# Will this change to a Trainium2 kernel pass its check?

The kernel runs 4 model parts in a row (aimv2, gmlpb, mamba370, rnnt) on the 8 cores of one Trainium2 chip. It is written with Tile and Bass and kept as a source tree under src/, which a build step joins into one file. The check builds it, runs it in the instruction-level simulator with the race detector on, and compares the outputs with a reference. The source before the change passes.

## The change

~~~diff
--- a/src/aimv2/attention.py
+++ b/src/aimv2/attention.py
@@ -95,6 +95,8 @@
         engines = ((nc.vector, k.dve), (nc.scalar, k.act))
         banks = k.bank[4:8]
         counts = [offset.product(k, i, bank) for i, bank in enumerate(banks)]
+        k.pe.hold(nc.sync, counts[3])
+        k.stream.issue("wzv")
         turned = [turn.copy(*at) for at in engines * 2]
         added = [offset.product_out(k, i, bank, counts[i], *engines[i % 2]) for i, bank in enumerate(banks)]
         for lane, c in turned[0:2]:
--- a/src/aimv2/dense.py
+++ b/src/aimv2/dense.py
@@ -13,8 +13,8 @@
     nc = k.nc
     with section(k, "aimv2_dense"):
         own, turn = Own(k), Turn(k)
+        k.stream.issue("wout0")
         rows = constants(k, k.io[0])
-        k.stream.issue("wout0")
         own.last_sums()
         own.sums(0)
         own.last_root()
@@ -51,7 +51,7 @@
         counts = [first_sums(k, 0, bank, cols=cols, late=(gate_up.GROUPS[-1][0], ready[-1])) for bank, cols in pieces]
         sums = gate_up.later(k, 0, (k.bank[1], k.bank[2]))
         ready = dense_in.norm_in(k, [(lambda i=i, p=p: first_out(k, 0, *p, counts[i]), p[1]) for i, p in enumerate(pieces)], k.bank[4])
-        k.stream.issue("down11")
+        k.stream.issue("down10")
         nc.scalar.preload_act_table_set(GELU)
         left = gate_up.later_out(k, 0, (k.bank[1], k.bank[2]), sums)
         k.io[0].hold(nc.tensor, rows)
@@ -66,6 +66,8 @@
         banks = [k.bank[b] for b in (3, 6, 7)]
         k.act.hold(nc.tensor, done[0])
         counts = dense_in.first_half(k, banks)
+        k.pe.hold(nc.sync, counts[-1])
+        k.stream.issue("down11")
         k.act.hold(nc.tensor, done[2])
         turn.tiles(k.bank[0:2], 2)
         sums = gate_up.later(k, 1, (k.bank[2], k.bank[4]))
--- a/src/common/outputs.py
+++ b/src/common/outputs.py
@@ -27,7 +27,7 @@
         return gather(k, ("y1_all", 768, 512, _tokens(k["y1"], ABC)), ("y0_all", 768, 1024, _tokens(k["y0_0"], ABC)))
 def store_early(k, y1, y0):
     mark = k.nc.dram_tensor("mark", [1, 16], BF16)
-    with k.tc.issue_after(k.nc.sync.dma_start(out=mark[:, :], in_=k["recv5_1"][0:1, 0, 0:16]).ins):
+    with k.tc.issue_after(k.nc.sync.dma_start(out=mark[:, :], in_=k["recvb_1"][0:1, 0, 0, 0:16]).ins):
         store(k, k.outs[1], y1[:])
         store(k, k.outs[0][0:768, :], y0[:])
 def late(k, after):
--- a/src/mamba370/own.py
+++ b/src/mamba370/own.py
@@ -18,29 +18,28 @@
     view, c = flip(k, bank, k["y1"][0:AB, :], AB, 4)
     k.pe.hold(k.nc.scalar, c)
     return k.act(k.nc.scalar.copy(k["y1T"][:], view))
-def gains(k, tiles, engine, lane):
-    k.stream.ready(engine, *sorted({f"mwo{t // 8}" for t in tiles}))
-    for t in tiles:
-        w, g = k[f"mwo{t // 8}"][:, t % 8], column(k, "mamba370_g_o", 16)[:, t:t + 1]
-        last = engine.activation(w, w, ACT.Copy, scale=g) if engine is k.nc.scalar else engine.tensor_scalar(w, w, g, None, ALU.mult)
-    return lane, lane(last)
-def squares(k):
-    nc, (m0, m1) = k.nc, (k[f"recv5_{f}"] for f in range(2))
-    first = k.act(nc.scalar.activation(k["sq"][:, 0], m0[:], ACT.Square))
-    return first, k.dve(nc.vector.tensor_tensor(k["sq"][:, 1], m1[:], m1[:], ALU.mult))
-def scale(k, squared, bank):
-    for f, lane in enumerate((k.act, k.dve)):
-        lane.hold(k.nc.tensor, squared[f])
+def gained(k):
+    nc, out = k.nc, []
+    for f in range(2):
+        m = k[f"recv5_{f}"]
+        c = k.dve(nc.vector.tensor_tensor(k["mg"][:, f], m[:], k["gfull"][:, f], ALU.mult))
+        out.append((c, k.act(nc.scalar.activation(k["sq"][:, f], m[:], ACT.Square))))
+    return out
+def scale(k, ready, bank):
+    for f in range(2):
+        k.act.hold(k.nc.tensor, ready[f][1])
         for c in range(CORES):
             last = mm(k, bank[:, 0:AB], k["ones"][:], k["sq"][:, f, c, :], f == c == 0, f == 1 and c == CORES - 1)
     return rstd(k, k["mrs"][:], bank[:, 0:AB], [(k.pe, k.pe(last))], 1 / INNER)
-def w_out(k, bank):
+def w_out(k, ready, bank):
     out = _tiles(bank)
+    k.stream.ready(k.nc.tensor, "mwo0", "mwo1")
     for f in range(2):
+        k.dve.hold(k.nc.tensor, ready[f][0])
         for c in range(CORES):
             for t in range(4):
                 tile = 2 * c + f
-                last = mm(k, out[:, t], k[f"mwo{tile // 8}"][:, tile % 8, 128 * t:128 * t + 128], k[f"recv5_{f}"][:, c, :], f == c == t == 0, f == 1 and c == 7)
+                last = mm(k, out[:, t], k[f"mwo{tile // 8}"][:, tile % 8, 128 * t:128 * t + 128], k["mg"][:, f, c, :], f == c == t == 0, f == 1 and c == 7)
         if f:
             k.pe(last)
         yield
--- a/src/mamba370/partial.py
+++ b/src/mamba370/partial.py
@@ -1,15 +1,19 @@
 from src.common.dims import ALU
 from src.common.vectors import column
-BANKS = ((3, "F0"), (6, "X3"), (4, "F1"), (1, "Uz1"))
+BANKS = ((3, "F0"), (0, "behind"), (2, "Uz0"), (7, "vd"))
 class Partial:
     def __init__(self, k, s):
         self.k, self.s = k, s
     def gain(self):
-        k, nc = self.k, self.k.nc
-        k.stream.ready(nc.vector, "mwos")
+        k, g = self.k, self.k.nc.gpsimd
+        self.s.need(g, "dt")
         for f in range(2):
-            last = nc.vector.tensor_scalar(k["mwos"][:, f], k["mwos"][:, f], column(k, "own_g_o", 2)[:, f:f + 1], None, ALU.mult)
-        self.s.mark("wo", k.dve, last)
+            cols = column(k, "mamba370_g_o", 16).rearrange("p (c f) -> p f c", f=2)[:, f]
+            g.tensor_copy(k["gfull"][:, f], cols.unsqueeze(2).to_broadcast([128, 8, 64]))
+        k.stream.ready(g, "mwos")
+        for f in range(2):
+            last = g.tensor_scalar(k["mwos"][:, f], k["mwos"][:, f], column(k, "own_g_o", 2)[:, f:f + 1], None, ALU.mult)
+        self.s.mark("wo", k.pool, last)
     def product(self, t):
         k, s, nc = self.k, self.s, self.k.nc
         number, reader = BANKS[t]
--- a/src/mamba370/plan.py
+++ b/src/mamba370/plan.py
@@ -40,6 +40,8 @@
     "sendb_1": (W + 2048, [128, CORES, 2, AB], BF16),
     "recvb_0": (RECV, [128, CORES, 2, AB], BF16),
     "recvb_1": (RECV + 2048, [128, CORES, 2, AB], BF16),
+    "gfull": (W + 20480, [128, 2, CORES, AB], BF16),
+    "mg": (W + 24576, [128, 2, CORES, AB], BF16),
     "sq": (W + 26624, [128, 2, CORES, AB], BF16),
     "y2": (W + 22528, [AB, DIM], BF16),
     "y1T": (W + 19712, [128, 4, AB], BF16),
--- a/src/mamba370/sequence.py
+++ b/src/mamba370/sequence.py
@@ -1,7 +1,7 @@
 from src.common.lanes import Steps
 from src.common.pe import warm
 from src.common.section import behind, finished, section
-from src.mamba370 import link, own, steps
+from src.mamba370 import link, steps
 from src.mamba370.mix import Mix
 from src.mamba370.partial import Partial
 from src.mamba370.project import Project, in_order
@@ -19,6 +19,7 @@
         rows = biases(k, k.io[0])
         p.dense("3", bank[1])
         steps.sizes(k, s, bank[7])
+        part.gain()
         p.evac("3", *dve)
         p.dense("2", bank[2])
         steps.logs(k, s, bank[7])
@@ -86,14 +87,12 @@
         mix.join(3)
         mix.product(3)
         mix.finish(1)
-        part.gain()
-        gained = [own.gains(k, tiles, *engine) for tiles, engine in ((range(0, 5), dve), (range(10, 14), act))]
         for t in range(4):
             part.product(t)
             part.out(t, *(act if t % 2 else dve))
-        gained += [own.gains(k, tiles, *engine) for tiles, engine in ((range(5, 10), dve), (range(14, 16), act))]
-        for h in range(2):
-            finished(k, f"mwo{h}", *gained)
+        for b, name in ((1, "Uz1"), (4, "F1"), (5, "X2"), (6, "X3")):
+            finished(k, f"bank{b}", s.at[name])
+        finished(k, ["dtap", "dskip"], s.at["K1"])
         finished(k, "pre", s.at["C0"])
         finished(k, "u", s.at["K1"])
         finished(k, [f"th{n}" for n in range(4)], s.at["Uz0"])
--- a/src/rnnt/last.py
+++ b/src/rnnt/last.py
@@ -14,10 +14,10 @@
         drive.biases(k, state)
         first_n = loop.early(k, state)
         padded = k.pool(nc.gpsimd.memset(k["trC"][:], 0.0))
-        squared = own.squares(k)
-        product = Feed(own.w_out(k, k.bank[2]))
+        gained = own.gained(k)
+        product = Feed(own.w_out(k, gained, k.bank[2]))
         product.take()
-        scale = own.scale(k, squared, k.bank[3])
+        scale = own.scale(k, gained, k.bank[3])
         product.drain()
         nc.scalar.preload_act_table_set(SIGMOID)
         ready = own.add(k, scale, k.bank[2], k.pe.n, "y2T0")
--- a/src/schedule.py
+++ b/src/schedule.py
@@ -11,7 +11,7 @@
 from src.rnnt.last import last
 from src.rnnt import loads as rnnt_loads
 LOADS = [*gmlpb_loads.POSITION, *aimv2_loads.FIRST, mamba_loads.W_IN[0], gmlpb_loads.W_OUT[0], *mamba_loads.W_IN[1:], *aimv2_loads.DOWN[0],
-         *gmlpb_loads.W_IN, *aimv2_loads.DOWN[1][:2], gmlpb_loads.W_OUT[1], aimv2_loads.DOWN[1][2], *mamba_loads.W_OUT, *rnnt_loads.GATES[2:],
+         *gmlpb_loads.W_IN, *aimv2_loads.DOWN[1][:2], gmlpb_loads.W_OUT[1], aimv2_loads.DOWN[1][2], mamba_loads.W_OUT[2], *mamba_loads.W_OUT[:2], *rnnt_loads.GATES[2:],
          *rnnt_loads.GATES[:2], *rnnt_loads.DENSE]
 SLOT = [*range(14), 1,
         0, 14, 2, 3,
@@ -19,7 +19,7 @@
         7, 0, 2,
         8, 9,
         10, 11,
-        13, 12, 0,
+        0, 13, 12,
         2, 7, 1, 14,
         10, 3, 4, 8, 0]
 def run(k):
~~~

## Review

The change loads mwos before mwo0 and mwo1, moves the o-gains and PSUM banks, and adds the tiles gfull and mg. How do the lines of src/mamba370/sequence.py order banks and stream issues?

~~~text
$ cat -n src/mamba370/sequence.py | sed -n '1,80p'
1	from src.common.lanes import Steps
2	from src.common.pe import warm
3	from src.common.section import behind, finished, section
4	from src.mamba370 import link, own, steps
5	from src.mamba370.mix import Mix
6	from src.mamba370.partial import Partial
7	from src.mamba370.project import Project, in_order
8	from src.rnnt.loads import biases
9	EXP = "exp_and_others"
10	def sequence(k):
11	    nc, bank = k.nc, k.bank
12	    act, dve = (nc.scalar, k.act), (nc.vector, k.dve)
13	    with section(k, "mamba_sequence"):
14	        s = Steps(k)
15	        p, mix, part = Project(k, s), Mix(k, s, bank[5:7]), Partial(k, s)
16	        in_order(k, s)
17	        s.need(nc.sync, "in4")
18	        k.stream.issue("rin1")
19	        rows = biases(k, k.io[0])
20	        p.dense("3", bank[1])
21	        steps.sizes(k, s, bank[7])
22	        p.evac("3", *dve)
23	        p.dense("2", bank[2])
24	        steps.logs(k, s, bank[7])
25	        nc.scalar.preload_act_table_set(EXP)
26	        p.dense("0", bank[0])
27	        p.evac("2", *dve)
28	        steps.softplus(k, s)
29	        steps.run(k, s, bank[7])
30	        p.dense("1", bank[1], "E3")
31	        p.evac("0", *act)
32	        steps.parts(k, s, bank[7])
33	        steps.rows(k, s, bank[7])
34	        p.evac("1", *act)
35	        p.conv("2", bank[3])
36	        steps.rows_out(k, s, bank[7])
37	        p.conv("3", bank[4])
38	        p.tanh("2")
39	        mix.spread(0)
40	        p.silu("2")
41	        mix.spread(1)
42	        p.tanh("3")
43	        mix.cut(0)
44	        p.conv("1", bank[3], "U2")
45	        p.silu("3")
46	        mix.near(0)
47	        mix.cut(1)
48	        p.conv("0", bank[4], "U3")
49	        p.tanh("1")
50	        mix.near(1)
51	        link.links(k, s, [bank[2], bank[0], bank[7]])
52	        p.silu("1")
53	        p.tanh("0")
54	        p.dense("z1", bank[1], "E1")
55	        link.diagonal(k, s)
56	        mix.far(0)
57	        p.silu("0")
58	        link.behind(k, s)
59	        mix.acc = bank[3:5]
60	        mix.spread(2)
61	        mix.skip(0, "U1")
62	        link.turn_values(k, s, bank[7], "behind")
63	        mix.far(1)
64	        mix.cut(2)
65	        mix.join(0)
66	        mix.spread(3)
67	        mix.skip(1, "U0")
68	        p.dense("z0", bank[2], "behind")
69	        k.stream.release("wf", k.pe, k.pe.n)
70	        p.tanh("z1")
71	        link.values(k, s, bank[7])
72	        mix.near(2)
73	        mix.product(0)
74	        mix.cut(3)
75	        mix.join(1)
76	        mix.far(2)
77	        mix.product(1)
78	        p.silu("z1")
79	        p.tanh("z0")
80	        mix.near(3)
~~~

Where does src/mamba370/plan.py place each tile, so that gfull and mg can be compared with its neighbours?

~~~text
$ cat -n src/mamba370/plan.py | sed -n '1,50p'
1	from src.common.arena import CONST, EXTRA, RECV
2	from src.common.arena import WORK as W
3	from src.common.dims import AB, BF16, CORES, F32
4	from src.mamba370.config import DIM, T
5	PLAN = {
6	    "dtap": (W + 41856, [128, 16, 128], BF16),
7	    "dskip": (W + 45952, [128, 2, 128], BF16),
8	    "hn": (W + 16896, [AB, 512], BF16),
9	    "mjunk": (W + 17920, [AB, 512], BF16),
10	    "send4": (W + 18944, [128, 4, AB], BF16),
11	    "mstats": (W + 64896, [128, 8], F32),
12	    "recv4": (RECV + 8704, [128, CORES, 4, AB], BF16),
13	    "mhT": (W + 20448, [128, 4, T], BF16),
14	    "pre": (W + 24544, [128, 4, 516], BF16),
15	    "u": (W + 28672, [128, 4, T], BF16),
16	    "zs": (W + 9728, [128, 2, T], BF16),
17	    **{n: (CONST + 2688 + 64 * i, [128, 4, 4], F32) for i, n in enumerate(("xb", "ab", "da", "runp"))},
18	    "parts": (CONST + 3744, [128, 4, 12], BF16),
19	    "runt": (CONST + 3840, [128, 4, 4], F32),
20	    "run3": (W + 47872, [12, T], BF16),
21	    "runc": (W + 51968, [128, 4, 4], F32),
22	    "dtc": (W + 52032, [128, 4, 4], F32),
23	    "vd": (W + 52096, [128, 4, 4, 64], BF16),
24	    "gt": (W + 54144, [128, 1280], BF16),
25	    "fd0": (W + 56704, [128, 1280], BF16),
26	    "fd1": (W + 16896, [128, 1280], BF16),
27	    "lt0": (W + 59264, [128, 1280], BF16),
28	    "lt1": (W + 61824, [128, 1280], BF16),
29	    "dg0": (W + 6144, [128, 4, 128], F32),
30	    "dg1": (W + 49920, [128, 4, 128], F32),
31	    "th0": (W, [128, T], BF16),
32	    "th1": (W + 1024, [128, T], BF16),
33	    "th2": (W + 2048, [128, T], BF16),
34	    "th3": (W + 3072, [128, T], BF16),
35	    "send5_0": (EXTRA + 6144, [128, CORES, AB], BF16),
36	    "send5_1": (EXTRA + 7168, [128, CORES, AB], BF16),
37	    "recv5_0": (RECV + 12800, [128, CORES, AB], BF16),
38	    "recv5_1": (RECV + 13824, [128, CORES, AB], BF16),
39	    "sendb_0": (W, [128, CORES, 2, AB], BF16),
40	    "sendb_1": (W + 2048, [128, CORES, 2, AB], BF16),
41	    "recvb_0": (RECV, [128, CORES, 2, AB], BF16),
42	    "recvb_1": (RECV + 2048, [128, CORES, 2, AB], BF16),
43	    "sq": (W + 26624, [128, 2, CORES, AB], BF16),
44	    "y2": (W + 22528, [AB, DIM], BF16),
45	    "y1T": (W + 19712, [128, 4, AB], BF16),
46	    "mrs": (W + 6144, [128, AB], F32),
47	    "mpart": (W + 6400, [128, 4, AB], F32),
48	    "y2T0": (W + 7424, [128, 4, AB], BF16),
49	    "y2T1": (W + 8192, [128, 4, AB], BF16),
50	}
~~~

gfull is at W + 20480 and mhT at W + 20448 in src/mamba370/plan.py, and [128, 4, T] BF16 needs T. This is hazard one: gfull over mhT while something may still read it. What do finished, behind and section in src/common/section.py do for a tile placed over another?

~~~text
$ cat -n src/common/section.py | sed -n '1,31p'
1	from contextlib import contextmanager
2	@contextmanager
3	def section(k, name):
4	    for lane in k.lanes:
5	        lane.restart()
6	    k.stream.restart()
7	    k.used, k.early, done = {}, {}, {}
8	    with k.tc.tile_critical(name=name, done=done):
9	        yield
10	        ends = [(lane, lane.n) for lane in k.lanes if lane.n and lane not in k.loose]
11	        for tensor_name, tensor in k.used.items():
12	            for lane, count in k.early.get(tensor_name, ends):
13	                done.setdefault((lane.sem, count), []).append(tensor[:])
14	        for lane in k.lanes:
15	            if lane.n:
16	                done.setdefault((lane.sem, lane.n), [])
17	    k.used = None
18	def finished(k, names, *at):
19	    last = {}
20	    for lane, count in at:
21	        last[lane] = max(count, last.get(lane, 0))
22	    at = tuple(last.items())
23	    for n in [names] if isinstance(names, str) else names:
24	        k.early[n] = at
25	def behind(k):
26	    t = k["scrap"]
27	    k.dve(k.nc.vector.memset(t[0:1, 0:1], 0.0))
28	    k.act(k.nc.scalar.copy(t[32:33, 0:1], k["eps"][32:33, :]))
29	    if k.pool.n:
30	        k.pool.hold(k.nc.gpsimd)
31	        k.pool(k.nc.gpsimd.memset(t[64:65, 0:1], 0.0))
~~~

How do lanes and Steps in src/common/lanes.py count and wait, and what does need do with a mark that is not yet set?

~~~text
$ cat -n src/common/lanes.py | sed -n '1,42p'
1	class Lane:
2	    def __init__(self, tc, name):
3	        self.sem, self.n, self.seen = tc.alloc_semaphore(name), 0, {}
4	    def restart(self):
5	        self.n, self.seen = 0, {}
6	    def __call__(self, inst, by=1):
7	        inst.then_inc(self.sem, by)
8	        self.n += by
9	        return self.n
10	    def dma(self, inst):
11	        return self(inst, 16)
12	    def hold(self, engine, count=None):
13	        count = self.n if count is None else count
14	        if count > self.seen.get(engine.engine, 0):
15	            engine.wait_ge(self.sem, count)
16	            self.seen[engine.engine] = count
17	class Ring:
18	    def __init__(self, items):
19	        self.items, self.turn = list(items), -1
20	        self.credit = [None] * len(self.items)
21	    def take(self, *engines):
22	        self.turn += 1
23	        credit = self.credit[self.turn % len(self.items)]
24	        for lane, count in credit or ():
25	            for engine in engines:
26	                lane.hold(engine, count)
27	        return self.items[self.turn % len(self.items)]
28	    def give(self, *credit):
29	        self.credit[self.turn % len(self.items)] = credit
30	class Steps:
31	    def __init__(self, k):
32	        self.k, self.at, self.reader = k, {}, {}
33	    def need(self, engine, *names):
34	        for name in names:
35	            lane, count = self.at[name]
36	            lane.hold(engine, count)
37	    def mark(self, name, lane, inst):
38	        self.at[name] = (lane, lane(inst))
39	    def take(self, engine, buffer, reader):
40	        if buffer in self.reader:
41	            self.need(engine, self.reader[buffer])
42	        self.reader[buffer] = reader
~~~

Does src/mamba370/project.py read mhT?

~~~text
$ cat -n src/mamba370/project.py | sed -n '1,48p'
1	from src.common.dims import A, AB, ACT, ALU, CORES, STEPS
2	from src.mamba370.config import VAL, Z
3	def cores(t):
4	    t = t.rearrange("p (c l) -> p c l", c=CORES)
5	    return t[:, :, 0:A].rearrange("p c (i j) -> p c i j", i=STEPS), t[:, :, A:AB]
6	def time(t):
7	    return t[:, 0:480].rearrange("p (i c j) -> p c i j", i=STEPS, c=CORES), t[:, 480:512].rearrange("p (c j) -> p c j", c=CORES)
8	def in_order(k, s):
9	    nc, recv, hT = k.nc, k["recv4"], k["mhT"]
10	    for t, (engine, lane) in enumerate(((nc.vector, k.dve), (nc.scalar, k.act), (nc.vector, k.dve), (nc.scalar, k.act))):
11	        copy = engine.copy if engine is nc.scalar else engine.tensor_copy
12	        s.mark(f"in{t}", lane, copy(hT[:, t, 0:480].rearrange("p (i c j) -> p i c j", i=STEPS, c=CORES), recv[:, :, t, 0:A].rearrange("p c (i j) -> p i c j", i=STEPS)))
13	    s.mark("in4", k.dve, nc.vector.tensor_copy(hT[:, :, 480:512].rearrange("p k (c j) -> p k c j", c=CORES), recv[:, :, :, A:AB].rearrange("p c k j -> p k c j")))
14	class Project:
15	    def __init__(self, k, s):
16	        self.k, self.s, self.bank, self.slot = k, s, {}, {}
17	    def dense(self, f, bank, *after):
18	        k, s = self.k, self.s
19	        lo = Z + 128 * int(f[1]) if f[0] == "z" else VAL + 128 * int(f)
20	        s.need(k.nc.tensor, *after)
21	        for kt in range(4):
22	            last = k.nc.tensor.matmul(bank[:].rearrange("p (c l) -> p c l", c=CORES), k["wf"][:, kt, lo:lo + 128], k["recv4"][:, :, kt, :], start=kt == 0, stop=kt == 3)
23	        self.bank[f] = bank
24	        s.mark("P" + f, k.pe, last)
25	    def evac(self, f, engine, lane):
26	        k, s = self.k, self.s
27	        s.need(engine, "P" + f)
28	        copy = engine.copy if engine is k.nc.scalar else engine.tensor_copy
29	        for out, src in zip(time(k["pre"][:, int(f), 4:516]), cores(self.bank[f][:])):
30	            last = copy(out, src)
31	        s.mark("E" + f, lane, last)
32	    def conv(self, f, bank, *after):
33	        k, s, n = self.k, self.s, int(f)
34	        s.need(k.nc.tensor, "E" + f, *after)
35	        for j in range(4):
36	            last = k.nc.tensor.matmul(bank[:], k["dtap"][:, 4 * n + j, :], k["pre"][:, n, 1 + j:513 + j], start=j == 0, stop=j == 3)
37	        self.bank[f] = bank
38	        s.mark("C" + f, k.pe, last)
39	    def tanh(self, f):
40	        k, s, used = self.k, self.s, list(self.slot)
41	        n = self.slot[f] = len(used) % 4
42	        s.need(k.nc.scalar, ("P" if f[0] == "z" else "C") + f, *(["U" + used[-4]] if len(used) > 3 else []))
43	        s.mark("T" + f, k.act, k.nc.scalar.activation(k[f"th{n}"][:], self.bank[f][:], ACT.Tanh))
44	    def silu(self, f):
45	        k, s, n = self.k, self.s, self.slot[f]
46	        out = k["zs"][:, int(f[1]), :] if f[0] == "z" else k["u"][:, int(f), :]
47	        s.need(k.nc.vector, "T" + f)
48	        s.mark("U" + f, k.dve, k.nc.vector.scalar_tensor_tensor(out, k[f"th{n}"][:], 1.0, self.bank[f][:], ALU.add, ALU.mult))
~~~

What tiles and engines do the lines of src/mamba370/steps.py use around dt?

~~~text
$ cat -n src/mamba370/steps.py | sed -n '1,56p'
1	from src.common.dims import ACT, ALU, BF16
2	from src.common.vectors import DT_BIAS
3	from src.mamba370.config import DT, T
4	def wide(t):
5	    return t.unsqueeze(1).to_broadcast([128, 4, 4])
6	def _total(bank):
7	    return bank[:, 16:32].rearrange("p (r h) -> p r h", r=4)
8	def sizes(k, s, bank):
9	    nc = k.nc
10	    s.need(nc.tensor, *[f"in{t}" for t in range(5)])
11	    for r in range(4):
12	        for kt in range(4):
13	            last = nc.tensor.matmul(bank[:, 4 * r:4 * r + 4], k["mhT"][:, kt, 128 * r:128 * r + 128], k["wf"][:, kt, DT:DT + 4], start=kt == 0, stop=kt == 3)
14	    s.mark("dt", k.pe, last)
15	def logs(k, s, bank):
16	    nc, act, xb, ab = k.nc, k.act, k["xb"], k["ab"]
17	    s.need(nc.vector, "dt")
18	    s.mark("xb", k.dve, nc.vector.tensor_tensor(xb[:], bank[:, 0:16].rearrange("p (r h) -> p r h", r=4), wide(k["spread"][:, DT_BIAS]), ALU.add))
19	    s.need(nc.scalar, "xb")
20	    for func, extra in ((ACT.Abs, {}), (ACT.Exp, {"scale": -1.0}), (ACT.Ln, {"bias": 1.0})):
21	        act.hold(nc.scalar)
22	        s.mark("ln", act, nc.scalar.activation(ab[:], (xb if func is ACT.Abs else ab)[:], func, **extra))
23	def softplus(k, s):
24	    nc, dve, dt = k.nc, k.dve, k["dtc"]
25	    s.need(nc.vector, "ln")
26	    s.mark("dtc", dve, nc.vector.scalar_tensor_tensor(dt[:], k["xb"][:], 0.0, k["ab"][:], ALU.max, ALU.add))
27	    s.need(nc.vector, "dtc")
28	    s.mark("da", dve, nc.vector.scalar_tensor_tensor(k["da"][:], dt[:], -1.0, wide(k["hf"][:]), ALU.mult, ALU.mult))
29	def run(k, s, bank):
30	    nc, da = k.nc, k["da"][:].rearrange("p r h -> p (r h)")
31	    s.need(nc.tensor, "da")
32	    nc.tensor.matmul(bank[:, 16:32], k["causalf"][:], da, start=True, stop=False, skip_group_check=True)
33	    for r in (3, 2, 1):
34	        last = nc.tensor.matmul(bank[:, 32 - 4 * r:32], k["onef"][:].to_broadcast([128, 128]), da[:, 0:4 * r], start=False, stop=r == 1, skip_group_check=True)
35	    s.mark("run", k.pe, last)
36	def parts(k, s, bank):
37	    nc, dve, out, left, runt = k.nc, k.dve, k["parts"], k["runp"], k["runt"]
38	    s.need(nc.vector, "run")
39	    dve(nc.vector.tensor_copy(out[:, :, 0:4], _total(bank)))
40	    dve(nc.vector.tensor_copy(runt[:], _total(bank)))
41	    s.mark("columns", dve, nc.vector.tensor_scalar(k["runc"][:], _total(bank), -1.0, None, ALU.mult))
42	    dve.hold(nc.vector)
43	    dve(nc.vector.tensor_tensor(left[:], runt[:], out[:, :, 0:4], ALU.subtract))
44	    dve.hold(nc.vector)
45	    dve(nc.vector.tensor_copy(out[:, :, 4:8], left[:]))
46	    dve.hold(nc.vector)
47	    s.mark("parts", dve, nc.vector.tensor_tensor(out[:, :, 8:12], left[:], out[:, :, 4:8], ALU.subtract))
48	def rows(k, s, bank):
49	    nc, ps = k.nc, bank[:].bitcast(BF16)[0:12, T:2 * T]
50	    s.need(nc.tensor, "parts")
51	    for r in range(4):
52	        last = nc.tensor.transpose(ps[:, 128 * r:128 * r + 128], k["parts"][:, r, :], k["ident"][:])
53	    s.mark("turned", k.pe, last)
54	def rows_out(k, s, bank):
55	    s.need(k.nc.vector, "turned")
56	    s.mark("rows", k.dve, k.nc.vector.tensor_copy(k["run3"][:], bank[:].bitcast(BF16)[0:12, T:2 * T]))
~~~

Line 13 shows mhT read in steps.sizes, which marks dt, while dense reads recv4, and gain waits for dt. Open hazards: mg and sq against other tiles; bank choices of BANKS; early finished marks. What are the last lines of the sequence, and which banks and tiles do they mark as finished?

~~~text
$ cat -n src/mamba370/sequence.py | sed -n '80,106p'
80	        mix.near(3)
81	        mix.join(2)
82	        mix.far(3)
83	        mix.product(2)
84	        p.silu("z0")
85	        mix.finish(0)
86	        mix.join(3)
87	        mix.product(3)
88	        mix.finish(1)
89	        part.gain()
90	        gained = [own.gains(k, tiles, *engine) for tiles, engine in ((range(0, 5), dve), (range(10, 14), act))]
91	        for t in range(4):
92	            part.product(t)
93	            part.out(t, *(act if t % 2 else dve))
94	        gained += [own.gains(k, tiles, *engine) for tiles, engine in ((range(5, 10), dve), (range(14, 16), act))]
95	        for h in range(2):
96	            finished(k, f"mwo{h}", *gained)
97	        finished(k, "pre", s.at["C0"])
98	        finished(k, "u", s.at["K1"])
99	        finished(k, [f"th{n}" for n in range(4)], s.at["Uz0"])
100	        finished(k, "bmd", (k.io[0], rows))
101	        for f in range(2):
102	            finished(k, f"send5_{f}", s.at[f"F{f}"])
103	            finished(k, f"sendb_{f}", s.at[f"O{2 * f}"], s.at[f"O{2 * f + 1}"])
104	        k.stream.release("mwos", *s.at["Y3"])
105	        behind(k)
106	        warm(k, k.bank[7], 1)
~~~

Which reader marks does src/mamba370/partial.py take for each bank?

~~~text
$ cat -n src/mamba370/partial.py | sed -n '1,25p'
1	from src.common.dims import ALU
2	from src.common.vectors import column
3	BANKS = ((3, "F0"), (6, "X3"), (4, "F1"), (1, "Uz1"))
4	class Partial:
5	    def __init__(self, k, s):
6	        self.k, self.s = k, s
7	    def gain(self):
8	        k, nc = self.k, self.k.nc
9	        k.stream.ready(nc.vector, "mwos")
10	        for f in range(2):
11	            last = nc.vector.tensor_scalar(k["mwos"][:, f], k["mwos"][:, f], column(k, "own_g_o", 2)[:, f:f + 1], None, ALU.mult)
12	        self.s.mark("wo", k.dve, last)
13	    def product(self, t):
14	        k, s, nc = self.k, self.s, self.k.nc
15	        number, reader = BANKS[t]
16	        s.need(nc.tensor, "wo", reader)
17	        for f in range(2):
18	            s.need(nc.tensor, f"F{f}")
19	            last = nc.tensor.matmul(k.bank[number][:], k["mwos"][:, f, 128 * t:128 * t + 128], k[f"send5_{f}"][:].rearrange("p c l -> p (c l)"), start=f == 0, stop=f == 1)
20	        s.mark(f"Y{t}", k.pe, last)
21	    def out(self, t, engine, lane):
22	        k, s = self.k, self.s
23	        s.need(engine, f"Y{t}")
24	        copy = engine.copy if engine is k.nc.scalar else engine.tensor_copy
25	        s.mark(f"O{t}", lane, copy(k[f"sendb_{t // 2}"][:, :, t % 2, :], k.bank[BANKS[t][0]][:].rearrange("p (c l) -> p c l", c=8)))
~~~

In which banks do the products of src/mamba370/mix.py run, and which step marks close each bank?

~~~text
$ cat -n src/mamba370/mix.py | sed -n '1,52p'
1	from src.common.dims import ACT, ALU
2	from src.mamba370.config import BEHIND, BLOCKS, HEAD
3	from src.mamba370.project import cores, time
4	class Mix:
5	    def __init__(self, k, s, banks):
6	        self.k, self.s, self.banks, self.acc = k, s, banks, None
7	    def spread(self, h):
8	        k, s = self.k, self.s
9	        s.need(k.nc.tensor, "rows", *([f"X{h - 2}"] if h > 1 else []))
10	        s.mark(f"S{h}", k.pe, k.nc.tensor.matmul(self.banks[h % 2][:], k["heads"][:, h:h + 1].to_broadcast([12, 128]), k["run3"][:], start=True, stop=True))
11	    def cut(self, h):
12	        k, s = self.k, self.s
13	        s.need(k.nc.vector, f"S{h}", "columns", *([f"D{h - 2}"] if h > 1 else []))
14	        bank = self.banks[h % 2][:].rearrange("p (a t) -> p a t", a=4)
15	        s.mark(f"M{h}", k.dve, k.nc.vector.tensor_tensor(k[f"dg{h % 2}"][:], bank, k["runt"][:, :, h].unsqueeze(2).to_broadcast([128, 4, 128]), ALU.min))
16	    def near(self, h):
17	        k, s, rc = self.k, self.s, self.k["runc"]
18	        s.need(k.nc.scalar, f"M{h}", "columns", *([f"J{h - 2}"] if h > 1 else []))
19	        for a in range(4):
20	            last = k.nc.scalar.activation(k[f"fd{h % 2}"][:, 128 * a:128 * a + 128], k[f"dg{h % 2}"][:, a, :], ACT.Exp, bias=rc[:, a, h:h + 1])
21	        s.mark(f"D{h}", k.act, last)
22	    def far(self, h):
23	        k, s, rc = self.k, self.s, self.k["runc"]
24	        s.need(k.nc.scalar, f"M{h}")
25	        for a, (lo, cols) in enumerate(BEHIND):
26	            last = k.nc.scalar.activation(k[f"fd{h % 2}"][:, BLOCKS + lo:BLOCKS + lo + cols], self.banks[h % 2][:, 128 * a + 128:512], ACT.Exp, bias=rc[:, a, h:h + 1])
27	        s.mark(f"X{h}", k.act, last)
28	    def join(self, h):
29	        k, s = self.k, self.s
30	        s.need(k.nc.vector, f"X{h}", "diagonal", "behind", *([f"R{h - 2}"] if h > 1 else []))
31	        s.mark(f"J{h}", k.dve, k.nc.vector.tensor_tensor(k[f"lt{h % 2}"][:], k[f"fd{h % 2}"][:], k["gt"][:], ALU.mult))
32	    def skip(self, f, *after):
33	        k, s = self.k, self.s
34	        s.need(k.nc.tensor, f"U{f}", *after)
35	        s.mark(f"K{f}", k.pe, k.nc.tensor.matmul(self.acc[f][:], k["dskip"][:, f, :], k["u"][:, f, :], start=True, stop=False, skip_group_check=True))
36	    def product(self, h):
37	        k, s, nc, i = self.k, self.s, self.k.nc, h % 2
38	        out = self.acc[h // 2][HEAD * i:HEAD * i + HEAD, :]
39	        s.need(nc.tensor, f"J{h}", "vd")
40	        for a in range(4):
41	            last = nc.tensor.matmul(out[:, 128 * a:128 * a + 128], k["vd"][:, a, h, :], k[f"lt{i}"][:, 128 * a:128 * a + 128], start=False, stop=a == 3, skip_group_check=True)
42	            if a < 3:
43	                lo, cols = BEHIND[a]
44	                last = nc.tensor.matmul(out[:, 128 * a + 128:512], k["vd"][:, a, h, :], k[f"lt{i}"][:, BLOCKS + lo:BLOCKS + lo + cols], start=False, stop=False, skip_group_check=True)
45	        s.mark(f"R{h}", k.pe, last)
46	    def finish(self, f):
47	        k, s = self.k, self.s
48	        send = k[f"send5_{f}"][:].rearrange("p c l -> p (c l)")
49	        s.need(k.nc.vector, f"R{2 * f}", f"R{2 * f + 1}", f"Uz{f}")
50	        for out, mix, gate in zip(cores(send), time(self.acc[f][:]), cores(k["zs"][:, f, :])):
51	            last = k.nc.vector.tensor_tensor(out, mix, gate, ALU.mult)
52	        s.mark(f"F{f}", k.dve, last)
~~~

Which banks do the link lines write and read, and what do the marks behind and vd cover?

~~~text
$ cat -n src/mamba370/link.py | sed -n '1,33p'
1	from src.common.dims import ALU, BF16
2	from src.mamba370.config import BEHIND, BLOCKS, T
3	def links(k, s, banks):
4	    nc = k.nc
5	    s.places = ((banks[0], 0), (banks[1], 0), (banks[2], 0), (banks[1], 384))
6	    s.need(nc.tensor, "U2", "U3")
7	    for a, (bank, at) in enumerate(s.places):
8	        t0 = 128 * a
9	        s.mark(f"L{a}", k.pe, nc.tensor.matmul(bank[:, at:at + T - t0], k["u"][:, 2, t0:t0 + 128], k["u"][:, 3, t0:T], start=True, stop=True))
10	def diagonal(k, s):
11	    s.need(k.nc.vector, "L3")
12	    for a, (bank, at) in enumerate(s.places):
13	        last = k.nc.vector.tensor_tensor(k["gt"][:, 128 * a:128 * a + 128], bank[:, at:at + 128], k["causal"][:], ALU.mult)
14	    s.mark("diagonal", k.dve, last)
15	def behind(k, s):
16	    s.need(k.nc.scalar, "diagonal")
17	    for a in range(3):
18	        bank, at = s.places[a]
19	        lo, n = BEHIND[a]
20	        last = k.nc.scalar.copy(k["gt"][:, BLOCKS + lo:BLOCKS + lo + n], bank[:, at + 128:at + 128 + n])
21	    s.mark("behind", k.act, last)
22	def turn_values(k, s, bank, *after):
23	    nc, ps = k.nc, bank[:].bitcast(BF16)
24	    s.need(nc.tensor, "U0", "U1", *after)
25	    for r in range(4):
26	        for f in range(2):
27	            last = nc.tensor.transpose(ps[:, 256 * r + 128 * f:256 * r + 128 * f + 128], k["u"][:, f, 128 * r:128 * r + 128], k["ident"][:])
28	    s.mark("V", k.pe, last)
29	def values(k, s, bank):
30	    nc = k.nc
31	    s.need(nc.vector, "V", "dtc")
32	    dt = k["dtc"][:].rearrange("p r h -> p (r h)").unsqueeze(2).to_broadcast([128, 16, 64])
33	    s.mark("vd", k.dve, nc.vector.tensor_tensor(k["vd"][:].rearrange("p r h e -> p (r h) e"), bank[:].bitcast(BF16).rearrange("p (g e) -> p g e", e=64), dt, ALU.mult))
~~~

BANKS maps product 3 to bank 7, and the section ends with warm on bank 7 at line 106, which makes a further hazard: a PE write under the O3 read. Does warm in src/common/pe.py hold any lane before it writes the bank?

~~~text
$ cat -n src/common/pe.py | sed -n '1,40p'
1	from src.common.dims import ALU, BF16
2	def mm(k, out, lhsT, rhs, start, stop=False):
3	    return k.nc.tensor.matmul(out, lhsT, rhs, start=start, stop=stop, skip_group_check=True)
4	def flip(k, bank, src, n, tiles, width=128):
5	    step = 1024 // tiles
6	    ps = bank[:].bitcast(BF16).rearrange("p (t n) -> p t n", n=step)
7	    for t in range(tiles):
8	        last = k.nc.tensor.transpose(ps[0:width, t, 0:n], src[:, width * t:width * t + width], k["ident"][0:n, 0:n])
9	    return ps[0:width, :, 0:n], k.pe(last)
10	def flip_out(k, out, view, count, cols=None):
11	    k.pe.hold(k.nc.vector, count)
12	    if cols is None:
13	        return k.dve(k.nc.vector.tensor_copy(out, view))
14	    tiles = view.shape[1]
15	    for t in range(tiles):
16	        c = k.dve(k.nc.vector.tensor_scalar(out[:, t, :], view[:, t, :], cols[:, t:t + 1], cols[:, tiles + t:tiles + t + 1], ALU.mult, ALU.add))
17	    return c
18	class Feed:
19	    def __init__(self, *pieces):
20	        self.queue = list(pieces)
21	    def add(self, *pieces):
22	        self.queue += pieces
23	    def take(self, n=1):
24	        for i in range(n):
25	            while self.queue:
26	                try:
27	                    next(self.queue[0])
28	                    break
29	                except StopIteration:
30	                    self.queue.pop(0)
31	            else:
32	                return i
33	        return n
34	    def drain(self):
35	        while self.take():
36	            pass
37	def warm(k, bank, n, columns=512):
38	    for _ in range(n):
39	        last = k.nc.tensor.matmul(bank[:, 0:columns], k["ones"][:], k["ones"][:, 0:1].to_broadcast([128, columns]), start=True, stop=True)
40	    return k.pe(last)
~~~

Line 39 shows warm issues PE matmuls with no hold, so the hazard against O3 on the Activation engine remains: product 3 in bank 7, read by the Activation engine, then warm on bank 7 with no hold. Does the check report a data race?

## Verdict

1. The change gives Partial product 3 bank 7 (reader mark vd) in place of bank 1, and adds gfull, mg and new load times.
2. gfull, W+20480 to W+22528, lies within mhT, but sizes (steps.py 10-14) reads mhT and marks dt, gain waits for dt, and dense reads recv4. y2 follows gfull; mg starts at W+24576 and sq at W+26624. The overlap of mg with pre crosses sections and is likely ordered by Tile; that was not read.
3. Before the products, banks 0, 2 and 7 are ordered by behind, Uz0 and vd.
4. After them, sequence.py 91-93 runs out(3) on the Activation engine: it waits for Y3, reads bank 7 and marks O3. sequence.py 106 is warm(k, bank[7], 1). pe.py 37-40 issues that matmul with no hold, and behind (section.py 25-31) holds nothing on the PE. Formerly bank 7's last reader, vd, was waited for by product (mix.py 39), and O3 read bank 1.
5. The PE therefore overwrites bank 7 straight after Y3 with nothing ordering it after the O3 read.
6. Open: the early bank and dtap marks look sound but are not wholly traced. Step 4 weighs most: data race.

Forecast: data race.

## The check

~~~text
tile_stack_aimv2_gmlpb_mamba370_rnnt.py: 52 modules, 2242 lines
E   concourse.bass_interp.WorkerRaceCondition: Worker process crashed during simulation: 1 (exit code 1), 2 (exit code 1), 3 (exit code 1), 4 (exit code 1), 5 (exit code 1), 6 (exit code 1), 7 (exit code 1), 8 (exit code 1)
E   Worker 1 raised bass_rust.PsumBankConflict: PSUM bank conflict (core 0): Activation READ(bank7) and the earlier PE WRITE(bank7) both use PSUM bank 7, partitions 0-31, and nothing orders them: the earlier instruction is PE instruction #1590 and engine Activation is only synchronized with PE instructions through #1589. Two engines may not access one 2048-byte PSUM bank within the same 32-partition quadrant at the same time, reads included and whether or not their bytes overlap (here partitions 0-127 on PE and 0-127 on Activation): the bank is one single-ported RAM per partition and the hardware does not arbitrate. On trn2 the NEFF runs to completion and NRT reports TRAINIUM_NC_ERROR_TYPE_PSUM_COLLISION (NRT_EXEC_COMPLETED_WITH_ERR, code 1004), a colliding read can return corrupted data and a colliding Activation or DVE write is mostly dropped; measured for every pairing of a PE write, an Activation read or write and a DVE read or write in one block, clean across quadrants and across banks. Order the two with a semaphore wait, or put them on different banks. (neuron-cc's scheduler f
E   Prior Instruction I-3920 :  PE Matmult out=[dt.float32@bank7_set:[[512, 128], [1, 512]]] in=[dt.bfloat16@timed_kernel/ones_101_set:[[128, 128], [0, 512]], dt.bfloat16@timed_kernel/ones_101_set:[[128, 128], [1, 128]]] start_tensor_calc=True stop_tensor_calc=True tile_size=(128, 128) tile_position=(0, 0)  update:S[pe]++1 layer=timed_kernel
E   Current Instruction I-3915 : ACT TensorCopy wait:S[pe]>=221 out=[dt.bfloat16@timed_kernel/sendb_1_3910_set+64:[[1024, 128], [128, 8], [1, 64]]] in=[dt.float32@bank7_set:[[512, 128], [1, 512]]]  update:S[act]++1 layer=timed_kernel
E   Prior WRITE AP: PhysicalAccessPattern(ap=[[512, 128], [1, 512]], offset=0, dtype=dt.float32, dynamic_ap_info=None, memref='bank7', memsetref='bank7_set', shape_register=None, bass_ap=None)
E   Current READ AP: PhysicalAccessPattern(ap=[[512, 128], [1, 512]], offset=0, dtype=dt.float32, dynamic_ap_info=None, memref='bank7', memsetref='bank7_set', shape_register=None, bass_ap=None)
E   Prior Instruction Traceback:
E     File "test_sim_stack_aimv2_gmlpb_mamba370_rnnt.py", line 1161, in test_tile_stack_aimv2_gmlpb_mamba370_rnnt
E       _rtest()
E     File "test_sim_stack_aimv2_gmlpb_mamba370_rnnt.py", line 867, in test_tile_stack_aimv2_gmlpb_mamba370_rnnt
E       _ret = tile_stack_aimv2_gmlpb_mamba370_rnnt_kernel(tc, ins, outs)
E     File "src/main.py:26, in tile_stack_aimv2_gmlpb_mamba370_rnnt_kernel
E       schedule__run(k)
E     File "src/schedule.py:37, in schedule__run
E       mamba370_sequence__sequence(k)
E     File "src/mamba370/sequence.py:105, in mamba370_sequence__sequence
E       common_pe__warm(k, k.bank[7], 1)
E     File "src/common/pe.py:39, in common_pe__warm
E       last = k.nc.tensor.matmul(bank[:, 0:columns], k["ones"][:], k["ones"][:, 0:1].to_broadcast([128, columns]), start=True, stop=True)
E   Current Instruction Traceback:
E     File "test_sim_stack_aimv2_gmlpb_mamba370_rnnt.py", line 1161, in test_tile_stack_aimv2_gmlpb_mamba370_rnnt
E       _rtest()
E     File "test_sim_stack_aimv2_gmlpb_mamba370_rnnt.py", line 867, in test_tile_stack_aimv2_gmlpb_mamba370_rnnt
E       _ret = tile_stack_aimv2_gmlpb_mamba370_rnnt_kernel(tc, ins, outs)
E     File "src/main.py:26, in tile_stack_aimv2_gmlpb_mamba370_rnnt_kernel
E       schedule__run(k)
E     File "src/schedule.py:37, in schedule__run
E       mamba370_sequence__sequence(k)
E     File "src/mamba370/sequence.py:92, in mamba370_sequence__sequence
E       part.out(t, *(act if t % 2 else dve))
E     File "src/mamba370/partial.py:29, in out
E       s.mark(f"O{t}", lane, copy(k[f"sendb_{t // 2}"][:, :, t % 2, :], k.bank[mamba370_partial__BANKS[t][0]][:].rearrange("p (c l) -> p c l", c=8)))
E   (The other workers' errors are in this exception's `raised`, and on stderr.)
1 failed
~~~

## Finding the cause

The check reports the conflict of step 5: Activation reads bank 7 for the copy at out, and the PE matmul of warm writes it with no order. The changed BANKS moved product 3 there. Does a PE wait for O3 ahead of warm cure that conflict, and does the message change to another fault?

The message names an Activation read of bank 7 from part.out and a PE write of bank 7 from warm. The change altered BANKS in src/mamba370/partial.py so that product 3 uses bank 7 in place of bank 1. The PE marks Y3, and out(3) on the Activation engine waits for Y3, copies bank 7 and marks O3. The final warm(k, k.bank[7], 1) of src/mamba370/sequence.py holds no lane in src/common/pe.py lines 37 to 40, so the PE issues it straight after Y3, before or during the copy. Before the change the last read of bank 7 was that of vd, which mix.product waits for on the PE. The changed bank number made warm lack its order after the new reader.

~~~diff
--- a/src/mamba370/sequence.py
+++ b/src/mamba370/sequence.py
@@ -102,5 +102,6 @@
             finished(k, f"sendb_{f}", s.at[f"O{2 * f}"], s.at[f"O{2 * f + 1}"])
         k.stream.release("mwos", *s.at["Y3"])
         behind(k)
+        s.need(nc.tensor, "O3")
         warm(k, k.bank[7], 1)
 
~~~

The PE waits for O3 before the warm matmul, so the conflict on bank 7 should disappear. O3 depends on Y3, which the PE has already issued, so no cycle of waits arises. The check likely passes, unless the early marks or the new tiles hide another fault.

~~~text
tile_stack_aimv2_gmlpb_mamba370_rnnt.py: 52 modules, 2243 lines
Relative error of output 0 in the simulator: 3.589e-03
Relative error of output 1 in the simulator: 5.473e-03
Relative error of output 2 in the simulator: 7.301e-03
Relative error of output 3 in the simulator: 8.536e-03
1 passed
~~~

## Why

The change sets the last entry of BANKS in src/mamba370/partial.py to bank 7, so part.out(3) copies bank 7 to sendb_1 on the Activation engine after waiting for Y3. At the end of src/mamba370/sequence.py, warm writes bank 7 from the PE, and warm in src/common/pe.py holds no lane. The first run raised a PsumBankConflict naming this write and this read. With s.need(nc.tensor, "O3") before warm as the one further edit, the check passed, which bears out the missing order.

In these versions, the final warm on bank 7 held where the PE had waited for the bank's last reader (vd before the change, O3 in the version that passed) and failed where no PE wait covered the read by out(3).

Read before the verdict: src/mamba370/sequence.py:1-80, src/mamba370/plan.py:1-50, src/common/section.py:1-31, src/common/lanes.py:1-42, src/mamba370/project.py:1-48, src/mamba370/steps.py:1-56, src/mamba370/sequence.py:80-106, src/mamba370/partial.py:1-25, src/mamba370/mix.py:1-52, src/mamba370/link.py:1-33, src/common/pe.py:1-40.
